# Will this change to a Trainium2 kernel pass its check?

The kernel runs 3 model parts in a row (starcoder3, gmlpb, pe) on the 8 cores of one Trainium2 chip. It is written with Tile and Bass and kept as a source tree under src/, which a build step joins into one file. The check builds it, runs it in the instruction-level simulator with the race detector on, and compares the outputs with a reference. The source before the change passes.

## The change

~~~diff
--- a/src/common/vectors.py
+++ b/src/common/vectors.py
@@ -17,8 +17,9 @@
         for name, source in names:
             self.at[name] = (page, self.used[page], len(blocks))
             for first, size in blocks:
-                row, at = rows[self.used[page] : self.used[page] + 1, 0:size], self.k.pid * own + first
-                dmas.append((row, self.k.ins[source][bass.ds(at, size)].unsqueeze(0)))
+                for col in range(0, 128, size):
+                    row = rows[self.used[page] : self.used[page] + 1, col : col + size]
+                    dmas.append((row, self.k.ins[source][bass.ds(self.k.pid * own + first, size)].unsqueeze(0)))
                 self.used[page] += 1
         assert self.used[page] <= 128
         return dmas
--- a/src/gmlpb/config.py
+++ b/src/gmlpb/config.py
@@ -4,4 +4,5 @@
 KT = WIDTH // P
 OWN = HALF // CORES
 BLOCKS = ((0, 128), (128, 64))
+WIDE = 256
 
--- a/src/gmlpb/features.py
+++ b/src/gmlpb/features.py
@@ -1,8 +1,7 @@
 from src.common.kern import ACT, OP
 from src.common.norm_rows import inverse_root
 from src.common.order import section
-from src.common.rows import by_tile, natural
-from src.gmlpb.config import BLOCKS, KT, OWN, P, TILES
+from src.gmlpb.config import BLOCKS, CORES, KT, OWN, P, TILES, WIDE
 def gates(k, b):
     m = k.mem
     with section(k, f"gm_gates{b}"):
@@ -27,14 +26,13 @@
 def values(k, b):
     m = k.mem
     with section(k, f"gm_values{b}"):
-        for i, (first, size) in enumerate(BLOCKS):
-            psum = k.bank(4 + i)[0:size, :]
+        for i in range(2):
+            psum = k.bank(4 + i)
             for kt in range(KT):
-                h = natural(m[f"gm_h{b}{kt // (KT // 2)}"][:, kt % (KT // 2), :, :], 0, TILES)
-                w = m[f"gm_wv{b}"][:, kt, first : first + size]
-                last = k.pe.matmul(by_tile(psum), w, h, start=kt == 0, stop=kt == KT - 1)
+                h = m[f"gm_h{b}{kt // (KT // 2)}"][:, kt % (KT // 2), :, :].rearrange("q c r -> q (c r)")
+                last = k.pe.matmul(psum, m[f"gm_wv{b}"][:, kt, P * i : P * i + P], h, start=kt == 0, stop=kt == KT - 1)
             k.ACT.wait(k.PE.mark(last))
-            out, bias = m[f"gm_u{i}"][:], k.vec(f"gm_bv{b}", i)[0:size]
+            out, bias = m[f"gm_u{i}"][:], k.vec(f"gm_bv{b}", i)
             k.over(k.ACT.mark(k.act.activation(out, psum, ACT.Gelu_apprx_tanh, bias=bias, scale=1.0)), 4 + i, f"gm_u{i}")
 def normalize(k, b):
     m, roots = k.mem, []
@@ -50,35 +48,37 @@
             for i in range(2):
                 t = 2 * half + i
                 args = mv[:, t, 0:1], mv[:, t, 1:2], OP.subtract, OP.mult
-                done = k.DVE.mark(k.dve.tensor_scalar(m[f"gm_n{half}"][:, i, :], m["gm_v"][:, t, :], *args))
+                for out, first in ((slice(0, OWN), 0), (slice(OWN, WIDE), BLOCKS[1][0])):
+                    done = k.DVE.mark(k.dve.tensor_scalar(m[f"gm_n{half}"][:, i, out], m["gm_v"][:, t, first:], *args))
             k.over(done, f"gm_n{half}")
 def mix(k, b):
     m = k.mem
     with section(k, f"gm_mix{b}"):
         for half in range(2):
-            for i, (first, size) in enumerate(BLOCKS):
-                psum = k.bank(4 + i)[0:size, :]
+            for i in range(2):
                 for j in range(2):
-                    n, w = m[f"gm_n{half}"][:, j, first : first + size], m[f"gm_wposT{b}"][:, 2 * half + j, :]
-                    last = k.pe.matmul(psum, n, w, start=half + j == 0, stop=half + j == 2)
+                    n, w = m[f"gm_n{half}"][:, j, P * i : P * i + P], m[f"gm_wposT{b}"][:, 2 * half + j, :]
+                    last = k.pe.matmul(k.bank(4 + i), n, w, start=half + j == 0, stop=half + j == 2)
                 if half:
-                    gate(k, b, i, size, psum, k.PE.mark(last))
-def gate(k, b, i, size, psum, ready):
+                    gate(k, b, i, k.PE.mark(last))
+def gate(k, b, i, ready):
     m = k.mem
     k.DVE.wait(ready)
-    z, c, gain = m[f"gm_z{i}"][:], m[f"gm_c{b}{i}"][:], k.vec(f"gm_gs{b}", i)[0:size]
-    k.over(k.DVE.mark(k.dve.scalar_tensor_tensor(z, psum, gain, c, OP.mult, OP.add)), 4 + i)
+    z, c, gain = m[f"gm_z{i}"][:], m[f"gm_c{b}{i}"][:], k.vec(f"gm_gs{b}", i)
+    k.over(k.DVE.mark(k.dve.scalar_tensor_tensor(z, k.bank(4 + i), gain, c, OP.mult, OP.add)), 4 + i)
     k.DVE.wait_own()
     k.over(k.DVE.mark(k.dve.tensor_tensor(z, z, m[f"gm_u{i}"][:], OP.mult)), f"gm_z{i}")
-def output(k, b):
+def send(k, b, meet):
+    m, pattern = k.mem, "R q (S f) -> S q R f"
+    meet.scatter(m[f"gm_zr{b}0"][:], m["gm_z0"][:], pattern)
+    half, received = BLOCKS[1][1], m[f"gm_zr{b}1"]
+    pairs = [(received[:half, 1:, :], m["gm_z1"][:half, :], None), (received[half:, :CORES, :], m["gm_z1"][half:, :], None)]
+    meet.exchanges(pairs, rearrange=pattern)
+def output(k, b, psum):
     m = k.mem
-    with section(k, f"gm_output{b}"):
-        for i in range(2):
-            for t in range(TILES):
-                z, w = m[f"gm_z{i}"][:, P * t : P * t + P], m[f"gm_wout{b}{i}"][:]
-                last = k.PE.mark(k.pe.matmul(k.bank(t), z, w, start=i == 0, stop=i == 1))
-                if i:
-                    line, copy = ((k.ACT, k.act.copy), (k.DVE, k.dve.tensor_copy))[t % 2]
-                    line.wait(last)
-                    k.over(line.mark(copy(m[f"gm_part{t}"][:], k.bank(t))), t, f"gm_part{t}")
+    pairs = [(m[f"gm_zr{b}0"][:, r, :], m[f"gm_wouta{b}"][:, r, :]) for r in range(CORES)]
+    pairs += [(m[f"gm_zr{b}1"][:, 2 * i + 1, :], m[f"gm_woutb{b}"][:, i, :]) for i in range(CORES // 2)]
+    for i, (z, w) in enumerate(pairs):
+        last = k.pe.matmul(psum, z, w, start=i == 0, stop=i == len(pairs) - 1)
+    return last
 
--- a/src/gmlpb/layer.py
+++ b/src/gmlpb/layer.py
@@ -13,11 +13,16 @@
         turn_vectors(k, 1, 5, scaled=[("pe_b_q", SCALE)])
 def weights(k):
     for b in range(2):
-        k.stream.send(loads.w_in(k, b) + loads.w_out(k, b) + [loads.positions(k, b)])
+        k.stream.send(loads.w_in(k, b) + [loads.positions(k, b)])
     k.stream.send(loads.late_biases(k))
+def late_weights(k, g):
+    (a0, b0), (a1, b1) = (loads.w_out(k, b) for b in range(2))
+    some = ([], [a0], [b0, b1], [a1])[g]
+    if some:
+        k.stream.send(some)
 def buffers(k, b):
     m = k.mem
-    return [m[f"gm_h{b}0"][:], m[f"gm_h{b}1"][:], m[f"gm_allstats{b}"][:]] + [m[f"gm_recv{b}{t}"][:] for t in range(TILES)]
+    return [m[f"gm_{name}"][:] for name in (f"h{b}0", f"h{b}1", f"allstats{b}", f"zr{b}0", f"zr{b}1")]
 def block(k, b, x, meet, late):
     m = k.mem
     rows.stats(k, b, x)
@@ -47,18 +52,16 @@
     warm(k, 2, f"mix{b}", bank=3)
     features.normalize(k, b)
     features.mix(k, b)
-    features.output(k, b)
-    pairs = [(m[f"gm_recv{b}{t}"][:], m[f"gm_part{t}"][:]) for t in range(TILES)]
-    for some in (pairs[:2], pairs[2:3], pairs[3:]):
-        meet.scatter_rows(*some)
+    features.send(k, b, meet)
     k.rest.fill(f"gm_parts{b}")
 def run(k):
     m = k.mem
     rows_ = lambda t: m["sc_y0" if t < TILES else "sc_y0_last"][16 * t : 16 * t + 16, :]
     low = Output(k, "y0_low", rows_, 512, k.outs[0][:, 0:512], range(TILES + 1))
     outs = buffers(k, 0) + buffers(k, 1) + k.rest.buffers(range(2)) + [low.all[:]]
-    with meeting(k, outs, n=len(outs) - 3) as meet:
+    with meeting(k, outs, n=len(outs) - 1, phases=2, roots=1) as meet:
         block(k, 0, lambda: m["sc_y0"][0:ROWS, :], meet, lambda: low.send(meet))
+        meet.phase_over()
         pe_layer.early_loads(k)
         rows.collect(k, 0, "gm_x")
         block(k, 1, lambda: m["gm_x"][:], meet, lambda: k.rest.send(meet, range(2)))
--- a/src/gmlpb/loads.py
+++ b/src/gmlpb/loads.py
@@ -1,5 +1,5 @@
 from concourse import bass
-from src.gmlpb.config import BLOCKS, HALF, OWN, P, ROWS
+from src.gmlpb.config import BLOCKS, HALF, OWN, P, ROWS, WIDE
 def vectors(k):
     pairs = []
     for b in range(2):
@@ -21,20 +21,22 @@
         row = k.ins[f"gmlpb_b_out{b}"][:].unsqueeze(0).to_broadcast([ROWS, 512])
         out.append((f"gm_bo{b}", [(k.mem[f"gm_bo{b}"][:], row)]))
         row = k.ins[f"gmlpb_b_pos{b}"].rearrange("p o -> o p").to_broadcast([P, 512])
-        out.append((f"gm_bp{b}", [(k.mem[f"gm_bp{b}"][:], row)]))
+        out.append((f"gm_bpos{b}", [(k.mem[f"gm_bpos{b}"][:], row)]))
     return out
 def positions(k, b):
     return f"gm_wpos{b}", [(k.mem[f"gm_wpos{b}"][:], k.ins[f"gmlpb_w_pos{b}"].rearrange("(t q) p -> q t p", q=P))]
 def w_in(k, b):
     w = k.ins[f"gmlpb_w_in{b}"].rearrange("(k p) f -> p k f", p=P)
-    loads = []
-    for name, first in (("wg", HALF), ("wv", 0)):
-        loads.append((f"gm_{name}{b}", [(k.mem[f"gm_{name}{b}"][:], w[:, :, bass.ds(k.pid * OWN + first, OWN)])]))
-    return loads
+    gates, values = k.mem[f"gm_wg{b}"], k.mem[f"gm_wv{b}"]
+    cols = lambda first, size: w[:, :, bass.ds(k.pid * OWN + first, size)]
+    first, size = BLOCKS[1]
+    twice = [(values[:, :, 0:OWN], cols(0, OWN)), (values[:, :, OWN:WIDE], cols(first, size))]
+    return [(f"gm_wg{b}", [(gates[:], cols(HALF, OWN))]), (f"gm_wv{b}", twice)]
 def w_out(k, b):
-    w = k.ins[f"gmlpb_w_out{b}"]
-    return [
-        (f"gm_wout{b}{i}", [(k.mem[f"gm_wout{b}{i}"][:], w[bass.ds(k.pid * OWN + first, size), :])])
-        for i, (first, size) in enumerate(BLOCKS)
-    ]
+    w, (first, size) = k.ins[f"gmlpb_w_out{b}"], BLOCKS[1]
+    one, two = k.mem[f"gm_wouta{b}"], k.mem[f"gm_woutb{b}"]
+    by_core = w.rearrange("(r f) n -> f r n", f=OWN)
+    by_pair = w.rearrange("(i h f) n -> h f i n", h=2, f=OWN)
+    halves = [(two[size * h : size * h + size], by_pair[h, first : first + size]) for h in range(2)]
+    return [(f"gm_wouta{b}", [(one[:], by_core[0:first])]), (f"gm_woutb{b}", halves)]
 
--- a/src/gmlpb/plan.py
+++ b/src/gmlpb/plan.py
@@ -1,5 +1,5 @@
 from src.common.kern import BF16, F32
-from src.gmlpb.config import KT, OWN, P, ROWS, TILES
+from src.gmlpb.config import CORES, KT, OWN, P, ROWS, TILES, WIDE
 from src.starcoder3.plan import RA, RB, RC, RD, SLOT
 def place(k, places):
     at, end = k.mem.place, places["end"]
@@ -7,13 +7,14 @@
         last = f"gm_{b}"
         slot, wide, small = RC + SLOT * b + 1024, RC + SLOT * (2 + b) + 1024, RC + SLOT * 4 + 1024
         at(f"gm_wg{b}", [128, KT, OWN], BF16, slot, ("sc_upA", last))
-        at(f"gm_wv{b}", [128, KT, OWN], BF16, slot + 1536, ("sc_upA", last))
-        at(f"gm_wout{b}0", [128, 512], BF16, slot + 3072, ("sc_upA", last))
-        at(f"gm_wout{b}1", [64, 512], BF16, slot + 4096, ("sc_upA", last))
+        at(f"gm_wv{b}", [128, KT, WIDE], BF16, slot + 1536, ("sc_upA", last))
+        at(f"gm_wouta{b}", [128, CORES, 512], BF16, RD + (10240, 27648)[b], ("gm_0", last))
+        at(f"gm_woutb{b}", [128, CORES // 2, 512], BF16, RD + (18432, 22528)[b], ("gm_0", last))
         at(f"gm_wposT{b}", [128, TILES, 512], BF16, wide, ("sc_upA", last))
-        at(f"gm_c{b}1", [64, 512], BF16, wide + 4096, ("sc_upA", last))
+        at(f"gm_c{b}1", [128, 512], BF16, wide + 4096, ("sc_upA", last))
         at(f"gm_c{b}0", [128, 512], BF16, small + 1024 * b, ("sc_upA", last))
         at(f"gm_wpos{b}", [128, TILES, 512], BF16, RB + SLOT * (3 + b) + 1024, ("sc_upA", "sc_upB"))
+        at(f"gm_bpos{b}", [P, 512], BF16, RB + SLOT * (3 + b) + 5120, ("sc_upA", "sc_upB"))
     for b in range(2):
         at(f"gm_bg{b}", [1, OWN], BF16, end + 1024 + 384 * b, ("start", "gm_1"))
         at(f"gm_bo{b}", [ROWS, 512], BF16, places["bias0"] + 1024 * b, ("sc_upA", "gm_1"))
@@ -22,24 +23,19 @@
     low, high = RA, RA + 12800
     for half in range(2):
         at(f"gm_h0{half}", [128, KT // 2, 8, ROWS], BF16, low + 2048 * half, ("gm_0", "gm_1"))
-        at(f"gm_h1{half}", [128, KT // 2, 8, ROWS], BF16, RD + 25600 + 2048 * half, ("gm_0", "gm_1"))
+        at(f"gm_h1{half}", [128, KT // 2, 8, ROWS], BF16, high + 7680 + 2048 * half, ("gm_0", "gm_1"))
         at(f"gm_h_own{half}", [128, KT // 2, ROWS], BF16, high + 3072 + 256 * half, ("gm_0", "gm_1"))
+        at(f"gm_n{half}", [128, 2, WIDE], BF16, low + 5632 + 1024 * half, ("gm_0", "gm_1"))
+        at(f"gm_u{half}", [128, 512], BF16, low + 7680 + 1024 * half, ("gm_0", "gm_1"))
+        at(f"gm_z{half}", [128, 512], BF16, low + 9728 + 1024 * half, ("gm_0", "gm_1"))
     at("gm_v", [128, TILES, OWN], BF16, low + 4096, ("gm_0", "gm_1"))
-    for half in range(2):
-        at(f"gm_n{half}", [128, 2, OWN], BF16, low + 5632 + 768 * half, ("gm_0", "gm_1"))
-    at("gm_u0", [128, 512], BF16, low + 7168, ("gm_0", "gm_1"))
-    at("gm_u1", [64, 512], BF16, low + 8192, ("gm_0", "gm_1"))
-    at("gm_z0", [128, 512], BF16, low + 9216, ("gm_0", "gm_1"))
-    at("gm_z1", [64, 512], BF16, low + 10240, ("gm_0", "gm_1"))
-    at("gm_stats", [128, TILES, 6], F32, low + 11264, ("gm_0", "gm_1"))
-    at("gm_allstats0", [128, 8, TILES, 6], F32, low + 11360, ("gm_0", "gm_1"))
-    at("gm_allstats1", [128, 8, TILES, 6], F32, RD + 33792, ("gm_0", "gm_1"))
+    at("gm_stats", [128, TILES, 6], F32, low + 11776, ("gm_0", "gm_1"))
+    for b in range(2):
+        at(f"gm_allstats{b}", [128, 8, TILES, 6], F32, (low + 11872, high + 3584)[b], ("gm_0", "gm_1"))
+        at(f"gm_zr{b}0", [128, CORES, ROWS], BF16, high + 4608 + 1024 * b, ("gm_0", "gm_1"))
+        at(f"gm_zr{b}1", [128, CORES + 1, ROWS], BF16, high + (11776, 13824)[b], ("gm_0", "gm_1"))
     at("gm_x", [ROWS, 512], F32, high, ("gm_0", "gm_1"))
     at("gm_rows_n", [ROWS, 512], BF16, high + 2048, ("gm_0", "gm_1"))
-    for t in range(TILES):
-        at(f"gm_part{t}", [128, 512], BF16, high + 3584 + 1024 * t, ("gm_0", "gm_1"))
-        at(f"gm_recv0{t}", [128, 512], BF16, high + 7680 + 1024 * t, ("gm_0", "gm_1"))
-        at(f"gm_recv1{t}", [128, 512], BF16, RD + 29696 + 1024 * t, ("gm_0", "gm_1"))
     at("gm_y", [ROWS, 512], BF16, high + 16384, ("gm_1", "end"))
     at("turn_temp", [128, KT * ROWS], F32, high + 17408, ("gm_0", "end"))
 
--- a/src/gmlpb/positions.py
+++ b/src/gmlpb/positions.py
@@ -1,14 +1,14 @@
 from src.common.flip import flip
 from src.common.kern import OP
 from src.common.order import Ring, section
-from src.gmlpb.config import BLOCKS, P, TILES
+from src.gmlpb.config import P, TILES
 def permute(k, b):
     m = k.mem
     with section(k, f"gm_permute{b}"):
-        for q in range(TILES):
-            out = m[f"gm_wperm{b}"][:, q, :].rearrange("q (c t p) -> q c t p", t=TILES, p=16)
-            raw = m[f"gm_wpos{b}"][:, q, :].rearrange("q (t c p) -> q c t p", t=TILES, p=16)
-            k.POOL.mark(k.pool.tensor_copy(out, raw))
+        pairs = [(m[f"gm_wperm{b}"][:, q, :], m[f"gm_wpos{b}"][:, q, :]) for q in range(TILES)]
+        for out, raw in (*pairs, (m[f"gm_bp{b}"][:], m[f"gm_bpos{b}"][:])):
+            out = out.rearrange("q (c t p) -> q c t p", t=TILES, p=16)
+            k.POOL.mark(k.pool.tensor_copy(out, raw.rearrange("q (t c p) -> q c t p", t=TILES, p=16)))
 def transpose(k, b, half):
     m = k.mem
     with section(k, f"gm_transpose{b}{half}"):
@@ -19,7 +19,8 @@
             view, turned = flip(k, bank, blocks, m["ident"][:], P)
             line, copy = lines[i]
             line.wait(turned)
-            banks.free(line.mark(copy(m[f"gm_wposT{b}"][:, :, P * q : P * q + P], view)))
+            out = m[f"gm_wposT{b}"][:].rearrange("k n (c t p) -> k n t c p", t=TILES, p=16)[:, :, q]
+            banks.free(line.mark(copy(out, view.rearrange("k n (c p) -> k n c p", p=16))))
         banks.over(k)
 def constants(k, b):
     m = k.mem
@@ -28,10 +29,9 @@
         for t in range(TILES):
             last = k.pe.matmul(sums, m["ones"][:], m[f"gm_wposT{b}"][:, t, :], start=t == 0, stop=t == TILES - 1)
         k.DVE.wait(k.PE.mark(last))
-        for i, (first, size) in enumerate(BLOCKS):
-            bias, c = k.vec(f"gm_bs{b}", i)[0:size], m[f"gm_c{b}{i}"]
-            args = sums[0:size, :], bias, m[f"gm_bp{b}"][0:size, :], OP.mult, OP.add
-            last = k.DVE.mark(k.dve.scalar_tensor_tensor(c[:], *args))
+        for i in range(2):
+            bias, c = k.vec(f"gm_bs{b}", i), m[f"gm_c{b}{i}"]
+            last = k.DVE.mark(k.dve.scalar_tensor_tensor(c[:], sums, bias, m[f"gm_bp{b}"][:], OP.mult, OP.add))
             k.over(last, f"gm_c{b}{i}")
         k.over(last, 4)
 
--- a/src/gmlpb/rows.py
+++ b/src/gmlpb/rows.py
@@ -1,10 +1,9 @@
-from src.common.collect import add_parts
 from src.common.flip import turn_rows
 from src.common.kern import OP
 from src.common.norm_rows import center_scale, row_stats
 from src.common.order import Ring, section
-from src.common.setup import idle
-from src.gmlpb.config import KT, ROWS, TILES
+from src.gmlpb import features
+from src.gmlpb.config import KT, ROWS
 def stats(k, b, x):
     with section(k, f"gm_rowstats{b}"):
         small = k.mem["small"]
@@ -26,9 +25,7 @@
 def collect(k, b, out):
     m = k.mem
     with section(k, f"gm_collect{b}"):
-        spare, received = Ring([1]), [m[f"gm_recv{b}{t}"][:] for t in range(TILES)]
-        psum, summed = add_parts(k, 0, received, ROWS, [], lambda i: i > 1 and idle(k, 1, spare))
-        spare.over(k)
-        k.DVE.wait(summed)
+        psum = k.bank(0)[0:ROWS, :]
+        k.DVE.wait(k.PE.mark(features.output(k, b, psum)))
         k.over(k.DVE.mark(k.dve.tensor_tensor(m[out][:], m["gm_x"][:], psum, OP.add)), out, 0)
 
--- a/src/schedule.py
+++ b/src/schedule.py
@@ -17,7 +17,7 @@
     with k.tc.manual_schedule():
         program(k)
 GAPS = {"low0": 1, "low1": 1, "gm_norm": 2, "gm_h": 3, "gm_stats00": 1, "gm_stats01": 1, "gm_stats1": 2}
-GAPS |= {"gm_parts0": 3, "gm_parts1": 2, "pe_norm": 2, "pe_h": 2}
+GAPS |= {"gm_parts0": 2, "gm_parts1": 2, "pe_norm": 2, "pe_h": 3}
 def program(k):
     k.rest = Rest(k, GAPS)
     setup.identity(k)
--- a/src/starcoder3/layer.py
+++ b/src/starcoder3/layer.py
@@ -110,6 +110,7 @@
             gm_positions.permute(k, b)
         for g in range(PIECES):
             up.blocks(k, B, range(g, g + 1))
+            gm_layer.late_weights(k, g)
         low_columns(k, range(B.first, TILES - 1), meet)
         gm_positions.transpose(k, 0, 0)
         k.rest.fill("low0")
--- a/src/starcoder3/plan.py
+++ b/src/starcoder3/plan.py
@@ -31,7 +31,7 @@
         at(f"sc_low_part{t}", [128, 512], BF16, RB + SLOT * t, ("sc_upB", "gm_0"))
         at(f"sc_low_recv{t}", [128, 512], BF16, RC + SLOT * t, ("sc_upA", "gm_0"))
         at(f"sc_high_part{t}", [128, 512 * (COLS - 1)], BF16, RB + SLOT * t + 1024, ("gm_0", "gm_1" if t < 2 else "pe_in"))
-        at(f"sc_high_recv{t}", [128, 512 * (COLS - 1)], BF16, RD + 5120 * t, ("gm_0", "end"))
+        at(f"sc_high_recv{t}", [128, 512 * (COLS - 1)], BF16, RD + 5120 * t, ("gm_0" if t < 2 else "pe_in", "end"))
     at("sc_affine", [128, 4, KT], F32, places["end"] + 2560, ("start", "sc_upA"))
     at("vec_rows1", [128, 128], BF16, places["end"] + 2944, ("start", "sc_upA"))
     at("sc_affine_raw", [4 * PIECES, P * PIECE], BF16, RC + 4 * SLOT + 1280, ("start", "sc_ln1"))
~~~

## Review

The change places gm_wouta, gm_woutb, gm_zr and gm_h1 tiles in RA and RD, and uses scatter, exchanges, phases and roots of a meeting. Where in src/ are these helpers likely to lie?

~~~text
$ grep -rnE 'def (scatter|scatter_rows|exchanges|exchange|phase_over|meeting|place|over|vec|fill|send|buffers|natural|by_tile|idle|add_parts|mark|wait|wait_own)\b' src
src/starcoder3/down.py:13:def send(k, meet, which, tiles):
src/starcoder3/kv.py:31:def send(k, meet):
src/starcoder3/q.py:51:    def over(self):
src/starcoder3/plan.py:5:def place(k, s):
src/starcoder3/rest.py:11:    def fill(self, gap):
src/starcoder3/rest.py:22:    def buffers(self, tiles):
src/starcoder3/rest.py:24:    def send(self, meet, tiles):
src/starcoder3/attend.py:60:def send(k, meet, tiles):
src/starcoder3/ln1.py:44:def send(k, meet, chunk):
src/pe/plan.py:4:def place(k, places):
src/common/kern.py:41:    def over(self, points, *names):
src/common/arena.py:31:    def place(self, name, shape, dtype, offset, life):
src/common/stream.py:13:    def send(self, loads, **how):
src/common/order.py:6:    def mark(self, instruction):
src/common/order.py:10:    def wait(self, *points):
src/common/order.py:16:    def wait_own(self):
src/common/order.py:28:    def over(self, k):
src/common/setup.py:7:def place(k, offset):
src/common/setup.py:48:def idle(k, n, banks):
src/common/rows.py:7:def natural(by_core, first, n):
src/common/rows.py:10:def by_tile(flat):
src/common/root.py:6:    def send(self, meet):
src/common/root.py:15:    def send(self, meet, i):
src/common/collect.py:5:def add_parts(k, bank, received, rows, extra, between=lambda i: None):
src/common/attention.py:59:    def over(self, mix):
src/common/exchange.py:26:    def exchange(self, out, mine, source=None, **pattern):
src/common/exchange.py:28:    def exchanges(self, triples, **pattern):
src/common/exchange.py:35:    def phase_over(self):
src/common/exchange.py:42:    def scatter(self, out, mine, pattern, source=None):
src/common/exchange.py:46:    def scatter_rows(self, *pairs):
src/common/exchange.py:49:def meeting(k, outs, stream=None, n=None, phases=0, roots=0):
src/gmlpb/layer.py:18:def buffers(k, b):
src/gmlpb/plan.py:4:def place(k, places):
src/build.py:181:    def place(name):
~~~

The definitions lie in src/common/exchange.py, src/common/arena.py, src/common/kern.py, src/common/order.py and src/common/stream.py among others. How does src/common/exchange.py build a meeting, count n, phases and roots, and carry out scatter and exchanges?

~~~text
$ cat -n src/common/exchange.py | sed -n '1,80p'
1	from contextlib import contextmanager
2	from concourse import bass, mybir
3	from concourse.libnrt import PhysicalAddress, get_dma_mask_from_physical, logical_to_physical_core_id
4	from src.common.kern import CORES, EVERYONE
5	class Meeting:
6	    def __init__(self, k, cc, n, phases, roots):
7	        self.k, self.cc, self.turn, self.sources = k, cc, 0, []
8	        self.locals, self.root_locals = list(cc.sems[n : n + phases]), list(cc.sems[n + phases : n + phases + roots])
9	        self.local = self.locals.pop(0) if phases else None
10	    def to_root(self, out, pieces):
11	        sem, local = self.cc.sems[self.turn], self.root_locals.pop(0) if self.root_locals else None
12	        self.turn += 1
13	        for arm in self.k.tc.SwitchCoreId([mybir.EngineType.Pool]):
14	            rank = arm.logical % CORES
15	            places = [logical_to_physical_core_id(arm.logical - rank + r, arm.node_id_4) for r in range(CORES)]
16	            root = PhysicalAddress.from_phys(places[0], node_id=arm.node_id_4)
17	            masks = [get_dma_mask_from_physical(place, places[0]) for place in places]
18	            moves = []
19	            for piece, rows in pieces:
20	                moves.append(([bass.Src(rows)], [bass.Dst(piece(rank), rid=root.rid, pnc=root.pnc, write_sem=sem.sem)]))
21	            self.cc.remote_dma_fused([bass.RemoteDMATransfer(dma_engine_mask=masks[rank], pieces=moves)], local_sem=local)
22	            if local:
23	                self.cc.wait_inc(local, bin(masks[rank]).count("1"), acquire_for_writing=[rows for _, rows in pieces])
24	            if rank == 0:
25	                self.cc.wait_inc(sem, sum(bin(mask).count("1") for mask in masks), acquire=[out])
26	    def exchange(self, out, mine, source=None, **pattern):
27	        self.exchanges([(out, mine, source)], **pattern)
28	    def exchanges(self, triples, **pattern):
29	        sem, total = self.cc.sems[self.turn], 0
30	        self.turn += 1
31	        for out, mine, source in triples:
32	            total += self.cc.remote_dma_broadcast_einops(out, mine, remote_sem=sem, local_sem=self.local, **pattern)
33	            self.sources.append(mine if source is None else source)
34	        self.cc.wait_inc(sem, total, acquire=[out for out, _, _ in triples])
35	    def phase_over(self):
36	        if self.local and self.sources:
37	            n = len(self.sources) * self.k.nc.gpsimd.remote_dma_broadcast_local_sem_inc
38	            self.cc.wait_inc(self.local, n, acquire_for_writing=self.sources)
39	        self.local, self.sources = self.locals.pop(0) if self.locals else None, []
40	    def gather(self, out, mine, pattern):
41	        self.exchange(out, mine, repeat=pattern)
42	    def scatter(self, out, mine, pattern, source=None):
43	        self.exchange(out, mine, source, rearrange=pattern)
44	    def gather_turned(self, all_, own):
45	        self.gather(all_.rearrange("q c b t -> q c (b t)"), own[:].rearrange("q b t -> q (b t)"), "R q f -> S q R f")
46	    def scatter_rows(self, *pairs):
47	        self.exchanges([(received, parts, None) for received, parts in pairs], rearrange="R (S p) f -> S (R p) f")
48	@contextmanager
49	def meeting(k, outs, stream=None, n=None, phases=0, roots=0):
50	    n = n or len(outs)
51	    with k.tc.collective(replica_groups=EVERYONE, shared_outs=outs, sems=n + phases + roots, stream=stream) as cc:
52	        one = Meeting(k, cc, n, phases, roots)
53	        yield one
54	        assert one.turn == n and not one.root_locals, "a semaphore of the meeting is not used"
55	        one.phase_over()
~~~

It takes one semaphore per exchange, the phase's local semaphore at lines 29 to 39, and one root local per to_root, with an assertion on the turns at line 54. In which order does src/gmlpb/layer.py run the stages, sends and rest fills around these exchanges?

~~~text
$ cat -n src/gmlpb/layer.py | sed -n '1,80p'
1	from src.common.exchange import meeting
2	from src.common.order import section
3	from src.common.root import Output
4	from src.common.setup import turn_vectors, warm
5	from src.gmlpb import features, loads, positions, rows
6	from src.gmlpb.config import ROWS, TILES
7	from src.pe import enter
8	from src.pe import layer as pe_layer
9	from src.pe.config import SCALE
10	from src.starcoder3 import down
11	def vectors(k):
12	    with section(k, "gm_vectors"):
13	        turn_vectors(k, 1, 5, scaled=[("pe_b_q", SCALE)])
14	def weights(k):
15	    for b in range(2):
16	        k.stream.send(loads.w_in(k, b) + loads.w_out(k, b) + [loads.positions(k, b)])
17	    k.stream.send(loads.late_biases(k))
18	def buffers(k, b):
19	    m = k.mem
20	    return [m[f"gm_h{b}0"][:], m[f"gm_h{b}1"][:], m[f"gm_allstats{b}"][:]] + [m[f"gm_recv{b}{t}"][:] for t in range(TILES)]
21	def block(k, b, x, meet, late):
22	    m = k.mem
23	    rows.stats(k, b, x)
24	    k.rest.fill("gm_norm")
25	    rows.turn(k, b, x)
26	    for half in range(2):
27	        meet.gather(m[f"gm_h{b}{half}"][:], m[f"gm_h_own{half}"][:], "R q b t -> S q b R t")
28	    rows.add_bias(k, b, x)
29	    positions.constants(k, b)
30	    k.rest.fill("gm_h")
31	    features.gates(k, b)
32	    stats, all_ = m["gm_stats"][:].rearrange("p t s -> p (t s)"), m[f"gm_allstats{b}"][:]
33	    meet.gather(all_.rearrange("p c t s -> p c (t s)"), stats, "R p f -> S p R f")
34	    if b:
35	        late()
36	    features.values(k, b)
37	    if b == 0:
38	        down.last_low_rows(k, 3)
39	        late()
40	    if b:
41	        enter.tables(k)
42	        k.rest.fill("gm_stats1")
43	    else:
44	        for half in range(2):
45	            positions.transpose(k, 1, half)
46	            k.rest.fill(f"gm_stats0{half}")
47	    warm(k, 2, f"mix{b}", bank=3)
48	    features.normalize(k, b)
49	    features.mix(k, b)
50	    features.output(k, b)
51	    pairs = [(m[f"gm_recv{b}{t}"][:], m[f"gm_part{t}"][:]) for t in range(TILES)]
52	    for some in (pairs[:2], pairs[2:3], pairs[3:]):
53	        meet.scatter_rows(*some)
54	    k.rest.fill(f"gm_parts{b}")
55	def run(k):
56	    m = k.mem
57	    rows_ = lambda t: m["sc_y0" if t < TILES else "sc_y0_last"][16 * t : 16 * t + 16, :]
58	    low = Output(k, "y0_low", rows_, 512, k.outs[0][:, 0:512], range(TILES + 1))
59	    outs = buffers(k, 0) + buffers(k, 1) + k.rest.buffers(range(2)) + [low.all[:]]
60	    with meeting(k, outs, n=len(outs) - 3) as meet:
61	        block(k, 0, lambda: m["sc_y0"][0:ROWS, :], meet, lambda: low.send(meet))
62	        pe_layer.early_loads(k)
63	        rows.collect(k, 0, "gm_x")
64	        block(k, 1, lambda: m["gm_x"][:], meet, lambda: k.rest.send(meet, range(2)))
65	    return low
~~~

The prints gave the stage order of a block. Where do the regions RA, RB, RC, RD and the SLOT size lie in src/starcoder3/plan.py, and which tiles of that layer live in RD?

~~~text
$ cat -n src/starcoder3/plan.py | sed -n '1,80p'
1	from src.common.kern import BF16, F32
2	from src.starcoder3.config import A, B, CHUNKS, COLS, HEADS, KT, P, PIECE, PIECES, ROWS, TILES, TOKENS, UP_BLOCKS, WIDTH
3	SLOT = 6144
4	RA, RB, RC, RD, RE, RF, S = 0, 31232, 61952, 92672, 129536, 147968, 166400
5	def place(k, s):
6	    at = k.mem.place
7	    weights(at)
8	    first_norm(at)
9	    for i, c in enumerate(CHUNKS):
10	        at(f"sc_x1{c.name}", [c.rows, WIDTH], BF16, s + 6144 * i, ("start", "end"))
11	    s += 12288
12	    at("sc_bias_kv", [4, P], BF16, s, ("start", "sc_kv"))
13	    places = {"bias0": s, "att": s + 4096, "mix": s + 16640, "h2own": s + 20480, "end": s + 24320}
14	    attention(at, places)
15	    for g in range(PIECES):
16	        at(f"sc_h2A_own{g}", [128, PIECE, A.rows], BF16, places["bias0"] + 2048 + 384 * g, ("sc_collectA", "sc_upA"))
17	        own = (places["h2own"] + 2560, places["end"] + 3200)[g // 2] + 576 * (g % 2)
18	        at(f"sc_h2B_own{g}", [128, PIECE, B.rows], BF16, own, ("sc_collectA", "sc_upA"))
19	        at(f"sc_h2A{g}", [128, 8, PIECE, A.rows], BF16, RA + 3200 * g, ("sc_collectA", "sc_upA"))
20	        at(f"sc_h2B{g}", [128, 8, PIECE, B.rows], BF16, RA + 12800 + 4608 * g, ("sc_collectA", "sc_upB"))
21	        at(f"sc_n2A{g}", [A.rows, P * PIECE], BF16, RB + 1536 * g, ("sc_collectA", "sc_collectA"))
22	        at(f"sc_n2B{g}", [B.rows, P * PIECE], BF16, RB + SLOT + 1536 * g, ("sc_collectA", "sc_upA"))
23	    at("sc_temp2", [128, PIECE * B.rows], F32, places["att"] + 11392, ("sc_collectA", "sc_upA"))
24	    for b in range(UP_BLOCKS):
25	        at(f"sc_hidA{b}", [128, 256], BF16, places["att"] + 512 * b, ("sc_upA", "gm_1"))
26	        at(f"sc_hidB{b}", [128, 384], BF16, places["att"] + 3072 + 768 * b, ("sc_upA", "pe_in"))
27	    for t in range(TILES):
28	        part = ("sc_collectA" if t == 4 else "sc_att", "sc_att" if t < 2 else "sc_collectA")
29	        at(f"sc_part{t}", [128, WIDTH], BF16, RB + SLOT * t, part)
30	        at(f"sc_recv{t}", [128, WIDTH], BF16, RC + SLOT * t, ("sc_att", "sc_collectA"))
31	        at(f"sc_low_part{t}", [128, 512], BF16, RB + SLOT * t, ("sc_upB", "gm_0"))
32	        at(f"sc_low_recv{t}", [128, 512], BF16, RC + SLOT * t, ("sc_upA", "gm_0"))
33	        at(f"sc_high_part{t}", [128, 512 * (COLS - 1)], BF16, RB + SLOT * t + 1024, ("gm_0", "gm_1" if t < 2 else "pe_in"))
34	        at(f"sc_high_recv{t}", [128, 512 * (COLS - 1)], BF16, RD + 5120 * t, ("gm_0", "end"))
35	    at("sc_affine", [128, 4, KT], F32, places["end"] + 2560, ("start", "sc_upA"))
36	    at("vec_rows1", [128, 128], BF16, places["end"] + 2944, ("start", "sc_upA"))
37	    at("sc_affine_raw", [4 * PIECES, P * PIECE], BF16, RC + 4 * SLOT + 1280, ("start", "sc_ln1"))
38	    at("sc_y0", [16 * (TILES - 1), 512], BF16, places["end"], ("gm_0", "end"))
39	    at("sc_y0_last", [ROWS, 512], BF16, places["mix"] + 2560, ("gm_0", "gm_1"))
40	    return places
41	def weights(at):
42	    for g in range(4):
43	        at(f"sc_wk{g}", [128, 6, 256], BF16, RB + SLOT * g, ("start", "sc_kv"))
44	        at(f"sc_wv{g}", [128, 6, 256], BF16, RB + SLOT * g + 3072, ("start", "sc_kv"))
45	        at(f"sc_wq{g}", [128, 6, 384], BF16, RE + 4608 * g, ("start", "sc_q"))
46	        at(f"sc_wup{g}", [128, 6, 768], BF16, RD + 9216 * g, ("start", "sc_upB"))
47	    for h in range(HEADS):
48	        at(f"sc_wo{h}", [128, WIDTH], BF16, RF + SLOT * h, ("start", "sc_collectA"))
49	    for b in range(UP_BLOCKS):
50	        base, first = (RE, "sc_att") if b < 3 else (RF, "sc_upA")
51	        at(f"sc_wdown{b}", [128, WIDTH], BF16, base + SLOT * (b % 3), (first, "gm_1"))
52	def first_norm(at):
53	    at("sc_x_0", [ROWS, WIDTH // 2], BF16, RC, ("start", "sc_ln1"))
54	    at("sc_x_1", [ROWS, WIDTH // 2], BF16, RB + 4 * SLOT, ("start", "sc_ln1"))
55	    at("sc_temp1", [128, PIECE * B.rows], F32, RC + 4 * SLOT + 3072, ("start", "sc_ln1"))
56	    at("sc_n", [ROWS, WIDTH], BF16, RC + SLOT, ("start", "sc_ln1"))
57	    own = RC + 2 * SLOT
58	    for g in range(PIECES):
59	        at(f"sc_h1A_own{g}", [128, PIECE, A.rows], BF16, own + 384 * g, ("start", "sc_kv"))
60	        at(f"sc_h1B_own{g}", [128, PIECE, B.rows], BF16, own + 1536 + 576 * g, ("start", "sc_kv"))
61	        at(f"sc_h1A{g}", [128, 8, PIECE, A.rows], BF16, RA + 3200 * g, ("start", "sc_q"))
62	        at(f"sc_h1B{g}", [128, 8, PIECE, B.rows], BF16, RA + 12800 + 4608 * g, ("start", "sc_att"))
63	    at("sc_v_own", [128, 2, ROWS], BF16, RC + 2 * SLOT + 3840, ("start", "sc_kv"))
64	    at("sc_k_dup", [128, 8, ROWS], BF16, RC + 2 * SLOT + 4352, ("start", "sc_kv"))
65	    at("sc_v_dup", [ROWS, 8, 128], BF16, RC + 3 * SLOT, ("start", "sc_kv"))
66	    at("sc_rot_raw", [128, 2, TILES, 64], BF16, RC + 3 * SLOT + 2048, ("start", "sc_ln1"))
67	    at("vec_rows0", [128, 128], BF16, RC + 3 * SLOT + 4608, ("start", "sc_q"))
68	def attention(at, places):
69	    s = places["att"]
70	    at("sc_q", [128, HEADS, TOKENS], BF16, s, ("sc_q", "sc_att"))
71	    at("sc_kT", [128, TOKENS], BF16, s + 3840, ("sc_q", "sc_att"))
72	    at("sc_v", [128, TILES, 128], BF16, s + 5120, ("sc_kv", "sc_att"))
73	    for i in range(3):
74	        at(f"sc_p{i}", [128, 512], BF16, s + 6400 + 1024 * i, ("sc_att", "sc_att"))
75	        at(f"sc_pT{i}", [128, 512], BF16, s + 9472 + 1024 * i, ("sc_att", "sc_att"))
76	    for i in range(3):
77	        at(f"sc_raw{i}", [128, 384], BF16, RB + 4 * SLOT + 768 * i, ("sc_q", "sc_att"))
78	    for i in range(4):
79	        at(f"sc_turn{i}", [128, 384], BF16, RB + 4 * SLOT + 2304 + 768 * i, ("sc_q", "sc_att"))
80	    at("sc_k_raw", [128, 8, ROWS], BF16, places["bias0"] + 1024, ("start", "sc_att"))
~~~

The prints gave RD at 92672 holding sc_wup until sc_upB and sc_high_recv at 5120 bytes per tile. Hazards to settle: RD overlaps with sc_wup and sc_high_recv, local semaphore counts. The source already runs the B up blocks piece by piece; the change adds a late_weights call after each piece. Does src/starcoder3/up.py read the whole of sc_wup for piece g inside one call, so that the load after it is legal?

~~~text
$ cat -n src/starcoder3/up.py | sed -n '1,40p'
1	from src.common.arena import BANKS
2	from src.common.kern import ACT
3	from src.common.order import section
4	from src.common.rows import by_tile, natural
5	from src.starcoder3.config import KT, P, PIECE, UP_BLOCKS
6	def block(k, chunk, b, pieces):
7	    m, bank = k.mem, BANKS["hidden"][b]
8	    psum = k.bank(bank)[:, 0 : chunk.size]
9	    for g in pieces:
10	        for i in range(PIECE):
11	            kt, moving = PIECE * g + i, natural(m[f"sc_h2{chunk.name}{g}"][:, :, i, :], 0, chunk.n)
12	            w = m[f"sc_wup{g}"][:, i, P * b : P * b + P]
13	            product = k.pe.matmul(by_tile(psum), w, moving, start=kt == 0, stop=kt == KT - 1)
14	    product = k.PE.mark(product)
15	    if kt == KT - 1:
16	        k.ACT.wait(product)
17	        hid = m[f"sc_hid{chunk.name}{b}"][:]
18	        done = k.ACT.mark(k.act.activation(hid, psum, ACT.Gelu_apprx_tanh, bias=k.vec("sc_b_up", b), scale=1.0))
19	        k.over(done, bank, f"sc_hid{chunk.name}{b}")
20	def blocks(k, chunk, pieces, which=range(UP_BLOCKS)):
21	    with section(k, f"sc_up{chunk.name}{pieces.start}{which.start}"):
22	        for b in which:
23	            block(k, chunk, b, pieces)
~~~

Lines 9 to 13 show that a call for piece g reads sc_wup of that g alone, so the B pieces finish each weight tile in turn; no over names sc_wup here. How do tiles get released and reused by address in src/common/arena.py?

~~~text
$ cat -n src/common/arena.py | sed -n '1,80p'
1	import math
2	from concourse import mybir
3	from src.stages import WHEN
4	SLAB = 207 * 1024
5	BANKS = {
6	    "scores": (0, 1),
7	    "turned": (2, 3),
8	    "mixed": 4,
9	    "beside": (5, 6, 7),
10	    "first_norm": (0, 1, 2, 3),
11	    "queries": (2, 3, 4, 5, 6, 7),
12	    "turn_a": (1, 2, 3),
13	    "hidden": (0, 1, 2, 3, 4, 5),
14	    "sums_b": (6, 7),
15	    "turn_b": (0, 1, 6, 7),
16	    "low": (4, 5, 6),
17	    "rest": (6, 7),
18	}
19	class Placed:
20	    def __init__(self, name, handle, touch):
21	        self.name, self.handle, self.touch, self.shape = name, handle, touch, handle.shape
22	    def __getitem__(self, key):
23	        self.touch(self.name, self.handle)
24	        return self.handle[key]
25	class Arena:
26	    def __init__(self, nc, touch):
27	        self.nc, self.touch = nc, touch
28	        self.base = -(-nc.sbuf_base // 32) * 32
29	        nc.alloc_sbuf_tensor("arena", [128, SLAB], mybir.dt.uint8)
30	        self.placed, self.tensors = [], {}
31	    def place(self, name, shape, dtype, offset, life):
32	        size, life = math.prod(shape[1:]) * mybir.dt.size(dtype), (WHEN[life[0]], WHEN[life[1]])
33	        assert offset % 32 == 0 and offset + size <= SLAB, (name, offset, size)
34	        for other, at, length, lives in self.placed:
35	            apart = at + length <= offset or offset + size <= at or lives[1] < life[0] or life[1] < lives[0]
36	            assert apart, f"{name} {offset, size, life} meets {other} {at, length, lives}"
37	        self.placed.append((name, offset, size, life))
38	        handle = self.nc.alloc_sbuf_tensor_at(name, list(shape), dtype, offset=self.base + offset)
39	        self.tensors[name] = Placed(name, handle, self.touch)
40	    def __getitem__(self, name):
41	        return self.tensors[name]
~~~

The arena refuses two tiles whose bytes and stage lives both overlap, requires multiples of 32, and calls a touch on each use. Does src/pe/layer.py open its meeting only after the collect of block 1, and when does it send the remaining high tiles?

~~~text
$ cat -n src/pe/layer.py | sed -n '1,80p'
1	from src.common.exchange import meeting
2	from src.common.kern import ACT
3	from src.common.order import Ring, section
4	from src.common.parts import Parts
5	from src.common.root import LastOutput, Output
6	from src.common.setup import idle, table, warm
7	from src.gmlpb import rows
8	from src.pe import attend, enter, loads, mlp, owned, qkv
9	from src.pe.config import COLS, TILES
10	def early_loads(k):
11	    k.stream.send([loads.tables(k), loads.w_qkv(k), loads.weights(k, "o")])
12	def late_loads(k):
13	    k.stream.send([loads.repeated(k, "pe_scales", ("ls_a", "ls_m")), loads.repeated(k, "pe_bias", ("b_o", "b_down"))])
14	    k.stream.send([loads.weights(k, "down"), loads.weights(k, "up")])
15	def send_parts(k, meet, pieces):
16	    for t, j in pieces:
17	        meet.scatter_rows((k.mem[f"pe_recv{t}{j}"][:], k.mem[f"pe_part{t}{j}"][:]))
18	def gather(k, meet, name):
19	    for half in range(2):
20	        meet.gather_turned(k.mem[f"{name}{half}"][:], k.mem[f"{name}_own{half}"])
21	def run(k, before):
22	    m = k.mem
23	    y1 = Output(k, "y1", lambda t: m["gm_y"][16 * t : 16 * t + 16, :], 512, k.outs[1][:, :], range(4))
24	    halves = [m[f"pe_out{j}"] for j in range(COLS)]
25	    y2 = LastOutput(k, halves, lambda t, cols: m[f"pe_y{cols.start // 512}"][16 * t : 16 * t + 16, :], k.outs[2], range(TILES))
26	    recv = [m[f"pe_recv{t}{j}"][:] for t in range(TILES) for j in range(COLS)]
27	    high = [k.rest.output(range(2))] + [k.rest.output(range(t, t + 1)) for t in range(2, 5)]
28	    roots = [one.all[:] for one in (y1, *high)] + [half[:] for half in halves]
29	    outs = [m[f"pe_h{i}"][:] for i in range(2)] + recv + [m[f"pe_h2{i}"][:] for i in range(2)] + roots
30	    n = len(outs) + len(recv) + 2
31	    with meeting(k, outs + k.rest.buffers(range(2, 5)), n=n, phases=2, roots=len(roots)) as meet:
32	        rows.collect(k, 1, "gm_y")
33	        k.rest.fill("pe_norm")
34	        enter.stats(k)
35	        enter.norm(k)
36	        gather(k, meet, "pe_h")
37	        k.rest.send(meet, range(2, 4))
38	        y1.send(meet)
39	        k.rest.fill("pe_h")
40	        late_loads(k)
41	        k.rest.sums(5)
42	        for one in (*before, y1):
43	            one.write()
44	        qkv.run(k)
45	        table(k, ACT.Exp)
46	        k.rest.send(meet, range(4, 5))
47	        high[0].send(meet)
48	        attend.run(k, k.rest.pieces(3))
49	        send_parts(k, meet, [(t, j) for t in range(TILES) for j in range(COLS)])
50	        k.rest.sums(2)
51	        k.sends.hold([f"pe_recv{TILES - 1}{COLS - 1}"])
52	        high[1].send(meet)
53	        high[0].write()
54	        owned.base(k, 0, lambda cols: m["gm_y"][0:48, :])
55	        warm(k, 6, "pe_parts")
56	        with section(k, "pe_mid"):
57	            sums, turns, spare = Ring([0, 1]), Ring([2, 3]), Ring([4])
58	            owned.collect_attention(k, sums)
59	            idle(k, 8, spare)
60	            owned.norm(k, turns)
61	            sums.over(k)
62	            turns.over(k)
63	            spare.over(k)
64	        table(k, ACT.Gelu_apprx_tanh)
65	        gather(k, meet, "pe_h2")
66	        meet.phase_over()
67	        with section(k, "pe_scale"):
68	            owned.scale(k, 1)
69	        for one in high[2:]:
70	            one.send(meet)
71	        owned.base(k, 1, lambda cols: m["pe_x4"][:, cols])
72	        warm(k, 18, "pe_h2")
73	        for one in high[1:]:
74	            one.write()
75	        with section(k, "pe_mlp"):
76	            banks, parts = Ring([0, 1, 2, 3]), Parts(k, Ring([4, 5, 6, 7]))
77	            ready = mlp.up(k, banks)
78	            mlp.down(k, parts, ready)
79	            banks.over(k)
80	            parts.banks.over(k)
~~~

The pe meeting opens at line 31 with pe_recv and high tiles 2 to 4 as outs, before rows.collect at line 32 reads gm_woutb1 (shares RD+22528 to RD+25600 with sc_high_recv4). Where does lib/ implement shared_outs on entry?

~~~text
$ grep -rnE 'shared_outs|def collective|def wait_inc|acquire_for_writing|local_sem_inc' lib/concourse
(library or docs, not printed)
~~~

The grep pointed to lib/concourse/tile.py, lines 629 to 727, for the collective's contract and wait_inc. Where in lib/concourse/tile.py is shared_outs explained or used in the ready signal?

~~~text
$ grep -rnE 'shared_outs|ready signal.*(reader|access|write)|another tensor|overlap' lib/concourse/tile.py
(library or docs, not printed)
~~~

The grep pointed to lib/concourse/tile.py lines 2271 to 2528 for the collective itself. How does the entry use shared_outs there?

~~~text
$ cat -n lib/concourse/tile.py | sed -n '2329,2408p'
(library or docs, not printed)
~~~

Lines 2353 to 2355 say that, except on HBM pairs, the shared buffers go with the first step of the barrier; the meeting here spans 8 cores and opens at line 31, so that step is traced ahead of the block 1 collect. Whether a peer's write of sc_high_recv4 can race the read of gm_woutb1 then turns on what that peer's send of tile 4, and the work on its Pool queue before it, wait for. Which code in src/ runs on Pool?

~~~text
$ grep -rnE 'POOL|\.pool|gpsimd|Pool|"pool"' src
src/starcoder3/residual.py:9:    k.pool.dma_start(out=x1[:], in_=row.to_broadcast([chunk.rows, WIDTH]), accum_op=OP.add, max_dma_last_dim=3072)
src/schedule.py:16:    k.sends = Stream(k, "pool", k.pool, 0)
src/common/kern.py:28:        engines = (("pe", nc.tensor), ("act", nc.scalar), ("dve", nc.vector), ("pool", nc.gpsimd))
src/common/kern.py:30:        self.PE, self.ACT, self.DVE, self.POOL = self.lines
src/common/kern.py:31:        self.pe, self.act, self.dve, self.pool = (Engine(self, line.engine, line) for line in self.lines)
src/common/norm_rows.py:19:    k.POOL.wait(k.DVE.mark(k.dve.tensor_scalar(variance, variance, eps, None, OP.add)))
src/common/norm_rows.py:20:    return k.POOL.mark(k.pool.tensor_tensor(variance, variance, k.mem["minus_half"][:rows, :cols], OP.pow))
src/common/setup.py:23:        k.POOL.mark(k.pool.memset(k.mem["minus_half"][:], -0.5))
src/common/setup.py:27:        k.pool.memset(m["ones"][:], 1.0)
src/common/setup.py:28:        k.pool.memset(m["vec_rows1"][:], 0.0)
src/common/consts.py:4:    k.POOL.mark(k.pool.memset(out, value))
src/common/consts.py:5:    k.POOL.wait_own()
src/common/consts.py:6:    k.POOL.mark(k.pool.affine_select(out, out, pattern, op, fill, base=base, channel_multiplier=step))
src/common/consts.py:24:    k.POOL.mark(k.pool.memset(out, 0.0))
src/common/consts.py:27:        k.POOL.wait_own()
src/common/consts.py:28:        k.POOL.mark(k.pool.affine_select(middle, middle, [[-1, 16]], OP.not_equal, 1.0, base=-16 * c, channel_multiplier=1))
src/common/exchange.py:13:        for arm in self.k.tc.SwitchCoreId([mybir.EngineType.Pool]):
src/common/exchange.py:37:            n = len(self.sources) * self.k.nc.gpsimd.remote_dma_broadcast_local_sem_inc
src/gmlpb/positions.py:11:            k.POOL.mark(k.pool.tensor_copy(out, raw))
~~~

The Pool lines show no Pool compute in qkv; the Pool compute nearest before the send is the norm in norm_rows, with the sends of lines 36 to 38 of src/pe/layer.py between them. What does send in src/starcoder3/down.py wait for and write, for high tile 4?

~~~text
$ cat -n src/starcoder3/down.py | sed -n '1,45p'
1	from src.common.collect import add_parts, picker, shifted
2	from src.common.kern import OP
3	from src.common.order import section
4	from src.starcoder3.config import A, B, CHUNKS, COLS, P, ROWS, TILES, UP_BLOCKS
5	def group(k, parts, t, j):
6	    m, chunk = k.mem, A if t < B.first else B
7	    at, cols = P * (t - chunk.first), slice(512 * j, 512 * j + 512)
8	    pairs = [(m[f"sc_hid{chunk.name}{b}"][:, at : at + P], m[f"sc_wdown{b}"][:, cols]) for b in range(UP_BLOCKS)]
9	    if j == 0:
10	        parts.group(f"sc_low_part{t}", m[f"sc_low_part{t}"][:], pairs)
11	    else:
12	        parts.group(f"sc_high_part{t}", m[f"sc_high_part{t}"][:, 512 * (j - 1) : 512 * j], pairs)
13	def send(k, meet, which, tiles):
14	    pairs = [(k.mem[f"sc_{which}_recv{t}"][:], k.mem[f"sc_{which}_part{t}"][:]) for t in tiles]
15	    for some in [[pair] for pair in pairs] if which == "low" else [pairs]:
16	        meet.scatter_rows(*some)
17	def low_rows(k, bank):
18	    m, cols, rows = k.mem, slice(0, 512), 16 * (TILES - 1)
19	    received = [m[f"sc_low_recv{t}"][:] for t in range(TILES - 1)]
20	    residual = [(shifted(k, c.rows, 16 * c.first, rows), m[f"sc_x1{c.name}"][:, cols]) for c in CHUNKS]
21	    psum, summed = add_parts(k, bank, received, rows, residual)
22	    k.DVE.wait(summed)
23	    return k.DVE.mark(k.dve.tensor_copy(m["sc_y0"][:], psum))
24	def last_low_rows(k, bank):
25	    m, first = k.mem, 16 * (TILES - 1)
26	    with section(k, "sc_low_last"):
27	        psum, w = k.bank(bank)[0:ROWS, :], shifted(k, B.rows, 16 * B.first, ROWS)
28	        k.pe.matmul(psum, picker(k, TILES - 1, ROWS), m[f"sc_low_recv{TILES - 1}"][:], start=True, stop=False)
29	        k.DVE.wait(k.PE.mark(k.pe.matmul(psum, w, m["sc_x1B"][:, 0:512], start=False, stop=True)))
30	        k.DVE.mark(k.dve.tensor_copy(m["sc_y0_last"][first:ROWS, :], psum[first:ROWS, :]))
31	def high_rows(k, chunk, j, banks):
32	    m, rows, cols, bank = k.mem, chunk.rows, slice(512 * j, 512 * j + 512), banks.take(k.PE)
33	    x1 = m[f"sc_x1{chunk.name}"]
34	    received = [m[f"sc_high_recv{t}"][:, 512 * (j - 1) : 512 * j] for t in chunk.tiles]
35	    psum, summed = add_parts(k, bank, received, rows, [])
36	    k.DVE.wait(summed)
37	    point = k.DVE.mark(k.dve.tensor_tensor(x1[:, cols], psum, x1[:, cols], OP.add))
38	    banks.free(point)
39	    return point
40	assert COLS == 6
~~~

Line 16 sends tile 4 by one scatter_rows, which wants the local parts and shows no wait for peers. The bytes and order that were read leave a remote write to sc_high_recv4 unordered with the block 1 read. Does the check report that as a race?

## Verdict

1. The change moves gm_h1 and w_out and adds gm_zr, and block 1 now ends in rows.collect through features.output.
2. Late loads: up.py lines 9 to 13 read sc_wup of one piece per call, so gm_wouta0, gm_woutb0, gm_woutb1 and gm_wouta1 land over finished pieces. Closed.
3. Counts: turns are 5+5+1+1 = 12. phase_over makes later writes to the sources of the local sends wait for the phase's local semaphore, before block 1. Closed.
4. pe/layer.py line 31 opens its meeting, with pe_recv and sc_high_recv2 to 4 as outs, before line 32 collects block 1.
5. gm_woutb1 (RD+22528 to 26624) meets sc_high_recv4 (RD+20480 to 25600). Formerly collect read gm_recv1 at RD+29696, outside the outs. Now a peer past its own collect sends tile 4 at line 46; down.py line 16 needs its local parts, and the Pool grep shows no Pool compute in qkv. The entry signal precedes the collect, so nothing read orders that write after this core's matmuls.
6. The arena compares stage lives, so the build accepts it.
7. Open: stages.py. Step 5 weighs most: data race.

Forecast: data race.

## The check

~~~text
tile_stack_starcoder3_gmlpb_pe.py: 50 modules, 2016 lines
E   concourse.bass_interp.WorkerRaceCondition: Worker process crashed during simulation: 1 (exit code 1), 2 (exit code 1), 3 (exit code 1), 4 (exit code 1), 5 (exit code 1), 6 (exit code 1), 7 (exit code 1), 8 (exit code 1)
E   Worker 1 raised bass_rust.RaceCondition: Multi-core race on timed_kernel/sc_high_recv4_254: prior op issued by core 0, current op issued by core 5 (detected on core 0)
E   WRITE(timed_kernel/sc_high_recv4_254) without proper synchronization with prior op READ(timed_kernel/gm_woutb1_272) which is core 0 PE instruction #1315, but this WRITE is only synchronized with core 0 PE instructions through #1294.
E   Prior Instruction I-4439 :  PE Matmult wait:S[collective_1_88]>=80 out=[dt.float32@bank0_set:[[512, 64], [1, 512]]] in=[dt.bfloat16@timed_kernel/gm_woutb1_272_set:[[2048, 128], [1, 512]], dt.bfloat16@timed_kernel/gm_zr11_305_set+64:[[576, 128], [1, 64]]] start_tensor_calc=False stop_tensor_calc=False tile_size=(128, 64) tile_position=(0, 0)  layer=timed_kernel
E   Current Instruction I-5747 :  PL RemoteDMABroadcastHostgenTriggerAnt wait:S[act_line]>=124 out=[dt.bfloat16@timed_kernel/sc_high_recv4_254_set:[[2560, 128], [1, 2560]]] in=[dt.bfloat16@timed_kernel/sc_high_part4_253_set:[[2560, 128], [1, 2560]]] contiguous_bytes=5120 remote_sem=128 remote_sem_name=collective_9_88 local_sem_update=SyncUpdate(sync_type='semaphore', id=149, ant_name='collective_30_88', update_mode='sem-add-imm', update_value=16, update_reg=None) src_stride_d=4194304 src_stride_i=262144 src_stride_j=0 dst_stride_s=4194304 dst_stride_i=262144 dst_stride_j=0 dim_i=16 dim_j=1 dst_shared=False cce=0 cce_dtype=0 replica_group_size=8 port_peer_only=False  layer=timed_kernel
E   Prior READ AP: PhysicalAccessPattern(ap=[[2048, 128], [1, 512]], offset=0, dtype=dt.bfloat16, dynamic_ap_info=None, memref='timed_kernel/gm_woutb1_272', memsetref='timed_kernel/gm_woutb1_272_set', shape_register=None, bass_ap=None)
E   Current WRITE AP: PhysicalAccessPattern(ap=[[2560, 16], [1, 2560]], offset=204800, dtype=dt.bfloat16, dynamic_ap_info=None, memref='timed_kernel/sc_high_recv4_254', memsetref='timed_kernel/sc_high_recv4_254_set', shape_register=None, bass_ap=None)
E   Shadow view of prior READ:1900
E   Shadow view of current WRITE:1994
E   Prior Instruction Traceback:
E     File "test_sim_stack_starcoder3_gmlpb_pe.py", line 1161, in test_tile_stack_starcoder3_gmlpb_pe
E       _rtest()
E     File "test_sim_stack_starcoder3_gmlpb_pe.py", line 867, in test_tile_stack_starcoder3_gmlpb_pe
E       _ret = tile_stack_starcoder3_gmlpb_pe_kernel(tc, ins, outs)
E     File "src/main.py:7, in tile_stack_starcoder3_gmlpb_pe_kernel
E       schedule__run(common_kern__Kern(tc, ins, outs))
E     File "src/schedule.py:18, in schedule__run
E       schedule__program(k)
E     File "src/schedule.py:29, in schedule__program
E       pe_layer__run(k, [low])
E     File "src/pe/layer.py:32, in pe_layer__run
E       gmlpb_rows__collect(k, 1, "gm_y")
E     File "src/gmlpb/rows.py:29, in gmlpb_rows__collect
E       k.DVE.wait(k.PE.mark(gmlpb_features__output(k, b, psum)))
E     File "src/gmlpb/features.py:82, in gmlpb_features__output
E       last = k.pe.matmul(psum, z, w, start=i == 0, stop=i == len(pairs) - 1)
E     File "src/common/kern.py:18, in call
E       return method(*args, **kwargs)
E   Current Instruction Traceback:
E     File "test_sim_stack_starcoder3_gmlpb_pe.py", line 1161, in test_tile_stack_starcoder3_gmlpb_pe
E       _rtest()
E     File "test_sim_stack_starcoder3_gmlpb_pe.py", line 867, in test_tile_stack_starcoder3_gmlpb_pe
E       _ret = tile_stack_starcoder3_gmlpb_pe_kernel(tc, ins, outs)
E     File "src/main.py:7, in tile_stack_starcoder3_gmlpb_pe_kernel
E       schedule__run(common_kern__Kern(tc, ins, outs))
E     File "src/schedule.py:18, in schedule__run
E       schedule__program(k)
E     File "src/schedule.py:29, in schedule__program
E       pe_layer__run(k, [low])
E     File "src/pe/layer.py:46, in pe_layer__run
...
E       trigger = self.tc.nc.gpsimd.remote_dma_broadcast_einops(
E     File "concourse/bass.py", line 830, in remote_dma_broadcast_einops
E   (The other workers' errors are in this exception's `raised`, and on stderr.)
1 failed
~~~

## Finding the cause

The check reports a race of core 5's write to sc_high_recv4 with core 0's PE read of gm_woutb1 in the collect at src/pe/layer.py line 32. Do the other workers' errors in check.log name the same pair of tensors, or a second pair such as pe_recv and gm_zr10?

~~~text
$ grep -rnE 'raised|RaceCondition|without proper synchronization|Multi-core race' check.log
33:bass_rust.RaceCondition: Multi-core race on timed_kernel/sc_high_recv4_254: prior op issued by core 1, current op issued by core 5 (detected on core 1)
110:bass_rust.RaceCondition: Multi-core race on timed_kernel/sc_high_recv4_254: prior op issued by core 3, current op issued by core 5 (detected on core 3)
187:bass_rust.RaceCondition: Multi-core race on timed_kernel/sc_high_recv4_254: prior op issued by core 4, current op issued by core 5 (detected on core 4)
263:bass_rust.RaceCondition: Multi-core race on timed_kernel/sc_high_recv4_254: prior op issued by core 5, current op issued by core 0 (detected on core 5)
340:bass_rust.RaceCondition: Multi-core race on timed_kernel/sc_high_recv4_254: prior op issued by core 2, current op issued by core 5 (detected on core 2)
416:bass_rust.RaceCondition: Multi-core race on timed_kernel/sc_high_recv4_254: prior op issued by core 7, current op issued by core 5 (detected on core 7)
492:bass_rust.RaceCondition: Multi-core race on timed_kernel/sc_high_recv4_254: prior op issued by core 6, current op issued by core 5 (detected on core 6)
568:bass_rust.RaceCondition: Multi-core race on timed_kernel/sc_high_recv4_254: prior op issued by core 0, current op issued by core 5 (detected on core 0)
642:E   concourse.bass_interp.WorkerRaceCondition: Worker process crashed during simulation: 1 (exit code 1), 2 (exit code 1), 3 (exit code 1), 4 (exit code 1), 5 (exit code 1), 6 (exit code 1), 7 (exit code 1), 8 (exit code 1)
643:E   Worker 1 raised bass_rust.RaceCondition: Multi-core race on timed_kernel/sc_high_recv4_254: prior op issued by core 0, current op issued by core 5 (detected on core 0)
644:E   WRITE(timed_kernel/sc_high_recv4_254) without proper synchronization with prior op READ(timed_kernel/gm_woutb1_272) which is core 0 PE instruction #1315, but this WRITE is only synchronized with core 0 PE instructions through #1294.
701:E   (The other workers' errors are in this exception's `raised`, and on stderr.)
~~~

All listed errors name sc_high_recv4, one detected on each core; the read of gm_woutb1 is printed for core 0, and no second pair is listed. One cure moves gm_woutb1 to other bytes, another moves the collect ahead of the meeting. Which tiles does src/common/setup.py place, and at which offset?

~~~text
$ grep -rnE 'at\(|place\(|places\[|offset' src/common/setup.py
7:def place(k, offset):
10:        at(name, [128, width], BF16, offset, ("start", "end"))
11:        offset += 2 * width
13:        at(f"vec{page}", [128, 128], F32, offset + 512 * page, ("start", "end"))
14:    at("small", [128, 64], F32, offset + 1024, ("start", "end"))
15:    at("minus_half", [128, 8], F32, offset + 1280, ("start", "end"))
16:    at("scratch", [128, 8], F32, offset + 1312, ("start", "end"))
18:        at(f"att_small{i}", [128, 2], F32, offset + 1344 + 32 * i, ("start", "end"))
19:    return offset + 1344 + 32 * SLOTS
~~~

In which order do the place calls and the stages lie in src/schedule.py, with what runs between the gmlpb run and the pe run?

~~~text
$ grep -rnE 'place|_layer|run\(|end' src/schedule.py
4:from src.gmlpb import layer as gm_layer
6:from src.pe import layer as pe_layer
10:def run(k):
11:    places = plan.place(k, setup.place(k, plan.S))
12:    gm_plan.place(k, places)
13:    pe_plan.place(k, places)
16:    k.sends = Stream(k, "pool", k.pool, 0)
28:    low = gm_layer.run(k)
29:    pe_layer.run(k, [low])
~~~

src/common/setup.py lines 7 to 19 and src/schedule.py line 11 push the end offset up, and no free 4096 bytes for gm_woutb1 were shown; schedule lines 28 and 29 run pe directly after gmlpb. Does tracing the collect of block 1 ahead of the pe meeting remove the race?

The message names a WRITE of sc_high_recv4 by core 5 and a READ of gm_woutb1 by PE instruction 1315 of core 0, ordered through instruction 1294 alone. src/gmlpb/plan.py puts gm_woutb1 at RD+22528 to RD+26624; sc_high_recv4 covers RD+20480 to RD+25600. src/pe/layer.py line 31 opens the meeting that lists sc_high_recv4 in its outs, so the ready signal is traced before line 32 reads gm_woutb1. A peer past its own collect and fills sends tile 4 at line 46 without anything from this core that follows its collect. The change set it off with the gm_woutb1 line in plan.py; shifting sc_high_recv2 to 4 to pe_in satisfied the arena's stage check since the life of gm_woutb1 ends at gm_1, while the collect that reads it stayed inside the pe meeting.

~~~diff
--- a/src/pe/layer.py
+++ b/src/pe/layer.py
@@ -28,8 +28,8 @@
     roots = [one.all[:] for one in (y1, *high)] + [half[:] for half in halves]
     outs = [m[f"pe_h{i}"][:] for i in range(2)] + recv + [m[f"pe_h2{i}"][:] for i in range(2)] + roots
     n = len(outs) + len(recv) + 2
+    rows.collect(k, 1, "gm_y")
     with meeting(k, outs + k.rest.buffers(range(2, 5)), n=n, phases=2, roots=len(roots)) as meet:
-        rows.collect(k, 1, "gm_y")
         k.rest.fill("pe_norm")
         enter.stats(k)
         enter.norm(k)
~~~

The check likely passes. The ready signal of the pe meeting is then traced after the collect and waits for its PE reads of gm_woutb1 and gm_zr10, so every peer's write to sc_high_recv4 and pe_recv follows them. The collect needs arrivals of the earlier meeting alone, so no deadlock is expected.

~~~text
tile_stack_starcoder3_gmlpb_pe.py: 50 modules, 2016 lines
Relative error of output 0 in the simulator: 5.286e-03
Relative error of output 1 in the simulator: 7.751e-03
Relative error of output 2 in the simulator: 8.249e-03
1 passed
~~~

The fix was run again with one part left out at a time (lines of the changed kernel):
- src/pe/layer.py:31: needed; without it: E   concourse.bass_interp.WorkerFailure: Worker process crashed during simulation: 1 (exit code 1), 2 (exit code 1), 5 (exit code 1), 7 (exit code 1), 8 (exit code 1)
- src/pe/layer.py:32: needed; without it: E   concourse.bass_interp.WorkerRaceCondition: Worker process crashed during simulation: 1 (exit code 1), 2 (exit code 1), 3 (exit code 1), 4 (exit code 1), 5 (exit code 1), 6 (exit code 1), 7 (exit c

## Why

In src/gmlpb/plan.py the change placed gm_woutb1 at RD+22528 to RD+26624, over sc_high_recv4 at RD+20480 to RD+25600. src/pe/layer.py opened the meeting that lists sc_high_recv4 among its outs, then ran the collect of block 1, whose matmuls read gm_woutb1. The RaceCondition names core 5's write to sc_high_recv4, sent from line 46, against core 0's PE instruction 1315, synchronized only through instruction 1294. With the collect moved ahead of the meeting and the overlap kept, the check passed.

In these runs, the collect of block 1 failed inside the meeting with gm_woutb1 over sc_high_recv4, and held inside it while its gm_recv1 tiles lay clear of sc_high_recv4, or ahead of it with the overlap kept.

Read before the verdict: src/common/exchange.py:1-80, src/gmlpb/layer.py:1-80, src/starcoder3/plan.py:1-80, src/starcoder3/up.py:1-40, src/common/arena.py:1-80, src/pe/layer.py:1-80, lib/concourse/tile.py:2329-2408, src/starcoder3/down.py:1-45.
